# Will this change to a Trainium2 kernel pass its check?

The kernel runs 3 model parts in a row (fastc, vitl, phimoe) on the 8 cores of one Trainium2 chip. It is written with Tile and Bass and kept as a source tree under src/, which a build step joins into one file. The check builds it, runs it in the instruction-level simulator with the race detector on, and compares the outputs with a reference. The source before the change passes.

## The change

~~~diff
--- a/src/fastc/config.py
+++ b/src/fastc/config.py
@@ -12,6 +12,9 @@
 SCALE = 0.125
 W_F1UP = Weight("w_f1up", "fastc_w_f1up", D, HID, "cols", 4)
 W_F1DOWN = Weight("w_f1down", "fastc_w_f1down", HID, D, "rows", 4)
+W_Q = Weight("w_q", "fastc_w_q", D, D)
+W_K = Weight("w_k", "fastc_w_k", D, D)
+W_V = Weight("w_v", "fastc_w_v", D, D)
 W_O = Weight("w_o", "fastc_w_o", D, D)
 W_PW1 = Weight("w_pw1", "fastc_w_pw1", D, 2 * D)
 W_PW2 = Weight("w_pw2", "fastc_w_pw2", D, D)
@@ -19,15 +22,6 @@
 W_F2DOWN = Weight("w_f2down", "fastc_w_f2down", HID, D, "rows", 4)
 FFN1 = dict(tag="f1", gain="g_f1", bias="b_f1", up=W_F1UP, b_up="b_f1up", down=W_F1DOWN, b_down="b_f1down", n=WIN)
 FFN2 = dict(tag="f2", gain="g_f2", bias="b_f2", up=W_F2UP, b_up="b_f2up", down=W_F2DOWN, n=OUT)
-EARLY = [("g_f1", 4), ("b_f1", 4), ("b_f1up", 16), ("b_f1down", 4), ("g_a", 4), ("b_a", 4), ("b_qk", 1)]
+EARLY = [("g_f1", 4), ("b_f1", 4), ("b_f1up", 16), ("b_f1down", 4), ("g_a", 4), ("b_a", 4), ("b_qk", 8)]
 LATE = [("b_o", 4), ("g_c", 4), ("b_c", 4), ("b_pw1", 8), ("taps", 36), ("g_dw", 4), ("b_dw", 4), ("b_pw2", 4), ("g_f2", 4), ("b_f2", 4), ("b_f2up", 16)]
-ALL8 = ("core_a", "core_b", "hbm")
-SHARDS = {
-    "fastc_w_q": (None, ALL8),
-    "fastc_w_k": (None, ALL8),
-    "fastc_w_v": (None, ALL8),
-    "fastc_b_q": (ALL8,),
-    "fastc_b_k": (ALL8,),
-    "fastc_b_v": (ALL8,),
-}
 
--- a/src/fastc/ffn.py
+++ b/src/fastc/ffn.py
@@ -25,7 +25,7 @@
     half, xh = k.tile("half_b"), k.tile("xh")
     for m in range(c.CH):
         nc.vector.tensor_scalar(half[:, m : m + 1], k.col(f["b_down"], m), 0.5, None, OP.mult)
-        nc.gpsimd.tensor_scalar(xh[:, m, :], x[:, m, :], half[:, m : m + 1], None, OP.add)
+        nc.vector.tensor_scalar(xh[:, m, :], x[:, m, :], half[:, m : m + 1], None, OP.add)
     ps = [banks.next() for _ in range(c.CH)]
     for j in range(c.HID // 128):
         for m in range(c.CH):
--- a/src/fastc/load.py
+++ b/src/fastc/load.py
@@ -20,7 +20,7 @@
     ])
 def vectors(k, group, names, engine):
     get = lambda n: [(0, 0, params.whole(k.src(f"fastc_{n}")))]
-    row = lambda n, col: (0, col, k.src(f"fastc_{n}").rearrange("(o p) -> o p", o=1))
+    row = lambda n, col: (0, col, k.src(f"fastc_{n}").rearrange("(h d) -> h d", d=c.HEAD))
     special = {"b_qk": [row("b_q", 0), row("b_k", c.HEAD)], "taps": [(0, 0, k.src("fastc_taps").rearrange("j (c p) -> (j c) p", p=128))]}
     params.load(k, group, names, {n: special[n] if n in special else get(n) for n, _ in names}, engine)
 def rows(k):
@@ -31,14 +31,11 @@
 def early_weights(k):
     c.W_F1UP.load(k, range(2, 4))
     c.W_F1DOWN.load(k)
-    w = k.tile("w_qkv")
-    parts = [(w[:, :, i * 64 : i * 64 + 64], k.src(f"fastc_w_{n}").rearrange("(c p) n -> p c n", p=128)) for i, n in enumerate("qkv")]
-    k.stream.load([w], parts)
-def middle_weights(k):
-    for weight in (c.W_O, c.W_PW1, c.W_PW2, c.W_F2UP):
+    for weight in (c.W_V, c.W_Q, c.W_K):
         weight.load(k)
-def last_weights(k):
-    c.W_F2DOWN.load(k)
+def late_weights(k):
+    for weight in (c.W_O, c.W_PW1, c.W_PW2, c.W_F2UP, c.W_F2DOWN):
+        weight.load(k)
 def turn_window(k, ring):
     nc, tok, x0 = k.nc, k.tile("x_tok"), k.tile("x0")
     n = c.HALF
--- a/src/fastc/plan.py
+++ b/src/fastc/plan.py
@@ -14,19 +14,22 @@
         Buf("h_f1", wide(c.WIN), BF16, "f1", "f1"),
         Buf("hid_f1", [P, c.HID // P, c.WIN], BF16, "f1", "f1"),
         Buf("h_own", wide(c.OWN), BF16, "qkv", "qkv"),
-        Buf("h_all", [P, 8, c.CH, c.OWN], BF16, "start", "qkv"),
-        Buf("h_a", [P, c.CH, c.FIRST_B], BF16, "qkv", "qkv"),
-        Buf("cos_n", [P, 2, 10, 32], BF16, "start", "qkv"),
-        Buf("cos_r", [P, 2, 10, 4, 32], BF16, "qkv", "qkv"),
-        Buf("cos_t", [P, 2, 8, c.OWN], BF16, "qkv", "qkv"),
-        Buf("swap", [P, P], BF16, "qkv", "qkv"),
+        Buf("cos_n", [P, 2, 2, 32], BF16, "start", "qkv"),
+        Buf("cos_r", [P, 2, 2, 4, 32], BF16, "f1", "qkv"),
+        Buf("cos_t", [P, 2, c.OWN], BF16, "f1", "qkv"),
+        Buf("swap", [P, P], BF16, "f1", "qkv"),
+        Buf("w_qk", [P, c.CH, 8, P], BF16, "f1", "qkv"),
         Buf("qk", [P, 8, c.OWN], BF16, "qkv", "qkv"),
         Buf("qk_c", [P, 3, c.OWN], BF16, "qkv", "qkv"),
         Buf("qk_s", [P, 3, c.OWN], BF16, "qkv", "qkv"),
+        Buf("qk_own", [P, 8, c.OWN], BF16, "qkv", "attn"),
+        Buf("v_own_b", [P, c.D], BF16, "qkv", "attn"),
+        Buf("v_own_a", [c.A, c.D], BF16, "qkv", "attn"),
+        Buf("v_got_a", [c.A, 8, c.HEAD], BF16, "f1", "attn"),
         Buf("q_aug", [P, c.TOKENS], BF16, "f1", "attn"),
         Buf("k_aug", [P, c.TOKENS], BF16, "f1", "attn"),
         Buf("v_ext", [P, 10, c.HEAD + 1], BF16, "f1", "attn"),
-        Buf("bv_row", [P, c.HEAD], BF16, "start", "qkv"),
+        Buf("bv_row", [P, c.D], BF16, "start", "qkv"),
         Buf("mix_nat", [P, 1408], BF16, "f1", "mix"),
         Buf("mix_win", [P, 8, c.WIN], BF16, "mix", "mix"),
         Buf("mix_got", [P, 9, c.WIN], BF16, "start", "mix"),
@@ -49,10 +52,9 @@
         Buf("y0_a", [c.A, c.D], BF16, "leave", "v_mix"),
         Buf("y0_all_b", [P, 8, c.D], BF16, "leave", "v_mix"),
         Buf("y0_all_a", [c.A, 8, c.D], BF16, "leave", "v_mix"),
-        Buf("w_qkv", [P, c.CH, 192], BF16, "start", "qkv"),
     ]
-    for w, last in ((c.W_F1UP, "f1"), (c.W_F1DOWN, "f1"), (c.W_O, "mix"), (c.W_PW1, "conv"), (c.W_PW2, "conv"), (c.W_F2UP, "f2"), (c.W_F2DOWN, "leave")):
-        out += weight_bufs(w, "attn" if w is c.W_F2DOWN else "start", last, BF16)
+    for w, last in ((c.W_F1UP, "f1"), (c.W_F1DOWN, "f1"), (c.W_Q, "qkv"), (c.W_K, "qkv"), (c.W_V, "qkv"), (c.W_O, "mix"), (c.W_PW1, "conv"), (c.W_PW2, "conv"), (c.W_F2UP, "f2"), (c.W_F2DOWN, "leave")):
+        out += weight_bufs(w, "start" if last in ("f1", "qkv") else "attn", last, BF16)
     out += params.plan("early", c.EARLY, "start", "f1", "qkv") + params.plan("late", c.LATE, "start", "qkv", "f2")
     for tag, n, first, last in (("f1", c.WIN, "f1", "f1"), ("a", c.WIN, "qkv", "qkv"), ("c", c.WIN, "conv", "conv"), ("dw", c.OUT, "conv", "conv"), ("f2", c.OUT, "f2", "f2")):
         out += norm.plan(tag, c.CH, n, first, last)
--- a/src/fastc/qkv.py
+++ b/src/fastc/qkv.py
@@ -1,9 +1,9 @@
 from src.common import norm
-from src.common.consts import swap_halves
-from src.common.project import held_rows, held_weights
+from src.common.project import held_rows
 from src.common.types import ACT, OP, P
 from src.fastc import config as c
-CHUNKS = ((0, 3), (3, 6), (6, 8))
+GROUPS = ((0, 3), (3, 6), (6, 8))
+PARTS = (("b", c.A, c.B), ("a", 0, c.A))
 def constants(k):
     nc, q_aug, k_aug = k.nc, k.tile("q_aug"), k.tile("k_aug")
     nc.gpsimd.memset(q_aug[c.HEAD :, :], 0.0)
@@ -11,46 +11,55 @@
     nc.gpsimd.memset(k_aug[c.HEAD : c.HEAD + 1, :], 1.0)
     nc.gpsimd.memset(k.tile("v_ext")[:, :, c.HEAD : c.HEAD + 1], 1.0)
     nc.gpsimd.memset(k.tile("mix_nat")[:], 0.0)
-def spread(k, x, bank):
-    nc, own, al = k.nc, k.tile("h_own"), k.tile("h_all")
+def weights(k):
+    for at, w in ((0, c.W_Q), (c.HEAD, c.W_K)):
+        src = k.tile(f"{w.name}0")[:].rearrange("p c (h d) -> p c h d", d=c.HEAD)
+        k.nc.gpsimd.tensor_copy(k.tile("w_qk")[:, :, :, at : at + c.HEAD], src)
+def landing(k):
+    return [k.tile(n) for n in ("q_aug", "k_aug", "v_ext", "v_got_a")]
+def normed(k, x, bank):
+    nc, own = k.nc, k.tile("h_own")
     cen, rstd = norm.feature_norm(k, "a", x, bank, k.tile("mean512"))
     for at, src, n in ((0, c.HALO, c.A), (c.A, c.WIN_A + c.HALO, c.B)):
         r = rstd[:, src : src + n].unsqueeze(1).to_broadcast([P, c.CH, n])
         nc.vector.tensor_tensor(own[:, :, at : at + n], cen[:, :, src : src + n], r, OP.mult)
     for i in range(c.CH):
         nc.vector.tensor_scalar(own[:, i, :], own[:, i, :], k.col("g_a", i), k.col("b_a", i), OP.mult, OP.add)
-    k.exchange.everywhere(al[:], own[:], "R p c t -> S p R c t")
-def project(k, ring):
-    nc, al, w = k.nc, k.tile("h_all"), k.tile("w_qkv")
-    qk, qc, qs, table, swap = (k.tile(n) for n in ("qk", "qk_c", "qk_s", "cos_t", "swap"))
-    q_aug, k_aug, v = k.tile("q_aug"), k.tile("k_aug"), k.tile("v_ext")
-    swap_halves(k, swap, 32)
-    for lo, hi in CHUNKS:
-        n = (hi - lo) * c.OWN
-        view = lambda ps: ps[:, 0:n].rearrange("p (r t) -> p r t", t=c.OWN)
+def values(k, ring):
+    nc, own = k.nc, k.tile("h_own")
+    for part, at, n in PARTS:
         ps = ring.next()
-        first = held_weights(k, view(ps), w, lambda j: al[:, lo:hi, j, :], 0, 128)
-        lo or k.stream.gate(first)
-        nc.scalar.activation(qk[:, lo:hi, :], view(ps), ACT.Identity, bias=k.col("b_qk"))
+        held_rows(k, ps[0:n, :], lambda j: own[:, j, at : at + n], lambda j: c.W_V.at(k, j, 0, c.D), c.CH)
+        nc.vector.tensor_tensor(k.tile(f"v_own_{part}")[:], ps[0:n, :], k.tile("bv_row")[0:n, :], OP.add)
+def keys_and_queries(k, ring):
+    nc, own, w, table = k.nc, k.tile("h_own"), k.tile("w_qk"), k.tile("cos_t")
+    qk, qc, qs, out = (k.tile(n) for n in ("qk", "qk_c", "qk_s", "qk_own"))
+    for lo, hi in GROUPS:
+        n = hi - lo
+        view = lambda ps: ps[:, 0 : n * c.OWN].rearrange("p (r t) -> p r t", t=c.OWN)
+        ps = ring.next()
+        for h in range(lo, hi):
+            held_rows(k, view(ps)[:, h - lo, :], lambda j: w[:, j, h, :], lambda j: own[:, j, :], c.CH)
+        for h in range(lo, hi):
+            nc.scalar.activation(qk[:, h, :], view(ps)[:, h - lo, :], ACT.Identity, bias=k.col("b_qk", h))
         turned = ring.next()
-        nc.tensor.matmul(view(turned), lhsT=swap[:], rhs=qk[:, lo:hi, :], start=True, stop=True)
-        cut = lambda t: t[:, 0 : hi - lo, :]
-        nc.vector.tensor_tensor(cut(qc), qk[:, lo:hi, :], table[:, 0, lo:hi, :], OP.mult)
-        nc.vector.tensor_tensor(cut(qs), view(turned), table[:, 1, lo:hi, :], OP.mult)
-        for at, out in ((0, q_aug), (c.HEAD, k_aug)):
-            a, b = (t[at : at + c.HEAD, 0 : hi - lo, :] for t in (qc, qs))
-            for start, n_tok, own in ((0, c.A, slice(0, c.A)), (c.FIRST_B, c.B, slice(c.A, c.OWN))):
-                dst = out[0 : c.HEAD, start + n_tok * lo : start + n_tok * hi].rearrange("p (r t) -> p r t", t=n_tok)
-                nc.vector.tensor_tensor(dst, a[:, :, own], b[:, :, own], OP.add)
-    h_a = k.tile("h_a")
-    for j in range(c.CH):
-        nc.vector.tensor_copy(h_a[:, j, :].rearrange("p (r t) -> p r t", t=c.A), al[:, :, j, 0 : c.A])
-    bias = k.tile("bv_row")[:].unsqueeze(1).to_broadcast([P, 5, c.HEAD])
-    for b0 in (0, 5):
-        ps = ring.next()
-        for b in range(b0, b0 + 5):
-            at = (b - b0) * c.HEAD
-            tokens = lambda j: h_a[:, j, b * 128 : b * 128 + 128] if b < 2 else al[:, b - 2, j, c.A :]
-            held_rows(k, ps[:, at : at + c.HEAD], tokens, lambda j: w[:, j, 128:], c.CH)
-        nc.vector.tensor_tensor(v[:, b0 : b0 + 5, 0 : c.HEAD], ps[:, 0 : 5 * c.HEAD].rearrange("p (b d) -> p b d", d=c.HEAD), bias, OP.add)
+        nc.tensor.matmul(view(turned), lhsT=k.tile("swap")[:], rhs=qk[:, lo:hi, :], start=True, stop=True)
+        wide = lambda i: table[:, i, :].unsqueeze(1).to_broadcast([P, n, c.OWN])
+        nc.vector.tensor_tensor(qc[:, 0:n, :], qk[:, lo:hi, :], wide(0), OP.mult)
+        nc.vector.tensor_tensor(qs[:, 0:n, :], view(turned), wide(1), OP.mult)
+        nc.vector.tensor_tensor(out[:, lo:hi, :], qc[:, 0:n, :], qs[:, 0:n, :], OP.add)
+def send(k):
+    qk, v = k.tile("qk_own"), k.tile("v_ext")
+    heads = lambda t: t[:].rearrange("p (s d) -> p s d", d=c.HEAD)
+    pairs = [(v[:, 2:10, 0 : c.HEAD], heads(k.tile("v_own_b"))), (k.tile("v_got_a")[:], heads(k.tile("v_own_a")))]
+    for name, at in (("q_aug", 0), ("k_aug", c.HEAD)):
+        for part, first, n in PARTS:
+            start = c.FIRST_B if part == "b" else 0
+            dst = k.tile(name)[0 : c.HEAD, start : start + 8 * n].rearrange("p (r t) -> p r t", t=n)
+            pairs.append((dst, qk[at : at + c.HEAD, :, first : first + n]))
+    k.exchange.turn_over(pairs, "R p S t -> S p R t")
+def place(k):
+    v, got = k.tile("v_ext"), k.tile("v_got_a")
+    src = got[:].rearrange("p (b r) d -> p b r d", r=4)
+    return [k.nc.gpsimd.tensor_copy(v[r * c.A : r * c.A + c.A, 0:2, 0 : c.HEAD], src[:, :, r, :]) for r in range(4)][0]
 
--- a/src/fastc/rope.py
+++ b/src/fastc/rope.py
@@ -1,24 +1,29 @@
+from concourse import bass
+from src.common.consts import swap_halves
 from src.common.types import BF16, OP
 from src.fastc import config as c
 def load(k):
     nat = k.tile("cos_n")
-    copies = [(nat[:, i, :, :], k.src(f"fastc_{n}").rearrange("(b p) d -> p b d", p=128)) for i, n in enumerate(("cos", "sin"))]
+    pid = k.nc.sync.partition_id()
+    copies = []
+    for i, name in enumerate(("cos", "sin")):
+        src = k.src(f"fastc_{name}")
+        copies.append((nat[0 : c.A, i, 0, :], src[bass.ds(pid * c.A, c.A), :]))
+        copies.append((nat[:, i, 1, :], src[bass.ds(pid * c.B + c.FIRST_B, c.B), :]))
     k.stream.load([nat], copies)
-def make(k, ring):
-    nc, nat, rep, table = k.nc, k.tile("cos_n"), k.tile("cos_r"), k.tile("cos_t")
-    for g in range(4):
-        nc.gpsimd.tensor_copy(rep[:, 0, :, g, :], nat[:, 0, :, :])
-        nc.gpsimd.tensor_scalar(rep[:, 1, :, g, :], nat[:, 1, :, :], 1.0 if g % 2 else -1.0, None, OP.mult)
+def copies(k):
+    nc, nat, rep = k.nc, k.tile("cos_n"), k.tile("cos_r")
+    swap_halves(k, k.tile("swap"), 32)
+    for n, b in ((c.A, 0), (c.B, 1)):
+        for g in range(4):
+            nc.gpsimd.tensor_copy(rep[0:n, 0, b, g, :], nat[0:n, 0, b, :])
+            nc.gpsimd.tensor_scalar(rep[0:n, 1, b, g, :], nat[0:n, 1, b, :], 1.0 if g % 2 else -1.0, None, OP.mult)
+def turn(k, ring):
+    nc, rep, table = k.nc, k.tile("cos_r"), k.tile("cos_t")
+    ps = ring.next(BF16)
     for i in range(2):
-        for b0 in range(0, 10, 5):
-            ps = ring.next(BF16)
-            for b in range(b0, b0 + 5):
-                at = (b - b0) * 128
-                nc.tensor.transpose(ps[:, at : at + 128], rep[:, i, b, :, :].rearrange("p g d -> p (g d)"), k.tile("eye")[:])
-            for b in range(b0, b0 + 5):
-                at = (b - b0) * 128
-                if b < 2:
-                    nc.vector.tensor_copy(table[:, i, 4 * b : 4 * b + 4, 0 : c.A], ps[:, at : at + 128].rearrange("p (r a) -> p r a", a=c.A))
-                else:
-                    nc.vector.tensor_copy(table[:, i, b - 2, c.A :], ps[:, at : at + 128])
+        for b, n, at in ((0, c.A, 0), (1, c.B, c.A)):
+            out = ps[:, i * c.OWN + at : i * c.OWN + at + n]
+            nc.tensor.transpose(out, rep[0:n, i, b, :, :].rearrange("p g d -> p (g d)"), k.tile("eye")[0:n, 0:n])
+    nc.vector.tensor_copy(table[:].rearrange("p i t -> p (i t)"), ps[:, 0 : 2 * c.OWN])
 
--- a/src/main.py
+++ b/src/main.py
@@ -1,9 +1,8 @@
-from src.fastc import config as f_config
 from src.phimoe import config as p_config
 from src.schedule import run
 from src.vitl import config as v_config
 def input_shard_spec():
-    return {**f_config.SHARDS, **v_config.SHARDS, **p_config.SHARDS}
+    return {**v_config.SHARDS, **p_config.SHARDS}
 def tile_stack_fastc_vitl_phimoe_kernel(tc, ins, outs):
     run(tc, ins, outs)
 
--- a/src/schedule.py
+++ b/src/schedule.py
@@ -49,23 +49,27 @@
     f_load.rows(k)
     f_load.vectors(k, "late", f_config.LATE, k.nc.sync)
     f_conv.edges(k)
-    f_load.middle_weights(k)
     consts.make(k)
     f_load.turn_window(k, low)
     ar.enter("f1")
-    k.exchange.open(k.tile("h_all"))
+    k.exchange.open(*f_qkv.landing(k))
     f_qkv.constants(k)
+    f_rope.copies(k)
     hid = f_ffn.hidden(k, k.tile("x0"), f_config.FFN1, high, low, 2, lambda: turn(k, "early", high))
+    f_qkv.weights(k)
+    f_rope.turn(k, low)
     f_ffn.down(k, k.tile("x0"), k.tile("x1"), f_config.FFN1, hid, high)
     ar.enter("qkv")
-    f_qkv.spread(k, k.tile("x1"), high)
+    f_qkv.normed(k, k.tile("x1"), high)
+    f_qkv.values(k, low)
+    f_qkv.keys_and_queries(k, low)
+    f_qkv.send(k)
     turn(k, "late", low)
-    f_rope.make(k, low)
+    warm(k, 10, 3)
+    ar.enter("attn")
+    k.stream.gate(f_qkv.place(k))
     f_conv.diagonals(k)
-    warm(k, 20, 3)
-    f_qkv.project(k, high)
-    ar.enter("attn")
-    f_load.last_weights(k)
+    f_load.late_weights(k)
     v_load.first(k)
     k.exchange.open(k.tile("mix_got"))
     f_attend.run(k)
~~~

## Review

The change moves the head split of attention from gathered activations to an exchange of q, k and v. This look asks where exchange and gate are defined.

~~~text
$ grep -rnE 'def (turn_over|everywhere|open|gate|load|enter|leave|exchange|next|held_rows|held_weights|swap_halves|warm|turn|tile|whole|plan|weight_bufs|at)\b' src
src/common/params.py:3:def plan(group, vectors, load, turned, last):
src/common/params.py:10:def load(k, group, vectors, sources, engine=None):
src/common/params.py:21:def turn(k, group, bank):
src/common/params.py:27:def whole(ap):
src/common/flags.py:4:    def enter(self, names):
src/common/norm.py:5:def plan(tag, chunks, n, first, last):
src/common/warm.py:1:def warm(k, count, bank):
src/common/arena.py:18:def weight_bufs(w, first, last, dtype):
src/common/arena.py:46:    def enter(self, stage):
src/common/arena.py:49:    def tile(self, name):
src/common/arena.py:63:    def next(self, dtype=F32):
src/common/stream.py:9:    def gate(self, inst):
src/common/stream.py:11:    def load(self, tiles, copies, engine=None):
src/common/stream.py:29:    def load(self, k, which=None):
src/common/stream.py:35:    def at(self, k, chunk, lo, hi):
src/common/project.py:1:def held_weights(k, out, w, x, m0, m1):
src/common/project.py:6:def held_rows(k, out, x, w, chunks):
src/common/consts.py:4:def plan(first, last):
src/common/consts.py:21:def swap_halves(k, out, half):
src/common/attention.py:136:    def turn(self, g):
src/common/attention.py:150:def plan(tag, units, keys, first, last):
src/common/exchange.py:6:    def open(self, *landing):
src/common/exchange.py:10:    def everywhere(self, out, src, pattern):
src/common/exchange.py:12:    def turn_over(self, pairs, pattern):
src/common/context.py:14:    def tile(self, name):
src/build.py:158:def load(name):
src/fastc/rope.py:3:def load(k):
~~~

The search showed exchange.py, stream.py, arena.py and params.py holding the shared mechanisms. This look asks how exchange.py opens landing tiles and which semaphores turn_over uses.

~~~text
$ cat -n src/common/exchange.py | sed -n '1,60p'
1	from contextlib import ExitStack
2	from src.common.types import GROUPS
3	class Exchange:
4	    def __init__(self, tc):
5	        self.tc, self.stack, self.cc, self.landing = tc, None, None, []
6	    def open(self, *landing):
7	        assert self.cc is None
8	        self.stack, self.landing = ExitStack(), [t[:] for t in landing]
9	        self.cc = self.stack.enter_context(self.tc.collective(replica_groups=GROUPS, shared_outs=self.landing, sems=1))
10	    def everywhere(self, out, src, pattern):
11	        return self.send([(out, src)], repeat=pattern)
12	    def turn_over(self, pairs, pattern):
13	        return self.send(pairs, rearrange=pattern)
14	    def send(self, pairs, **how):
15	        (recv,) = self.cc.sems
16	        inc = sum(self.cc.remote_dma_broadcast_einops(out, src, remote_sem=recv, **how) for out, src in pairs)
17	        self.cc.wait_inc(recv, inc, acquire=self.landing)
18	        self.stack.close()
19	        self.cc = None
~~~

The printed lines did not yet show what a gate does to later loads. This look asks how stream.py orders loads after a gate and on which engine queue the loads go.

~~~text
$ cat -n src/common/stream.py | sed -n '1,60p'
1	from concourse import mybir
2	from src.common.types import P
3	LANES = 12
4	SYNC = mybir.DependencyInfo(mybir.DependencyClass.Sync, mybir.DependencyReason.DATA)
5	class Stream:
6	    def __init__(self, tc):
7	        self.tc, self.nc, self.turn, self.after = tc, tc.nc, 0, None
8	        self.lanes = [tc.alloc_semaphore(f"stream{i}") for i in range(LANES)]
9	    def gate(self, inst):
10	        self.after = inst
11	    def load(self, tiles, copies, engine=None):
12	        engine = engine or self.nc.sync
13	        lane = self.lanes[self.turn % LANES]
14	        self.turn += 1
15	        done = {}
16	        with self.tc.tile_critical(name=f"load_{tiles[0].tensor.name if hasattr(tiles[0], 'tensor') else self.turn}", done=done) as section:
17	            for dst, src in copies:
18	                engine.dma_start(dst, src).then_inc(lane, 16)
19	            done[(lane, 16 * len(copies))] = [t[:] for t in tiles]
20	        if self.after is not None:
21	            self.tc.add_manual_dep(section, self.after.ins.name, SYNC, reason="stream gate")
22	class Weight:
23	    def __init__(self, name, source, rows, cols, axis="cols", pieces=1, part=P):
24	        self.name, self.source, self.axis, self.pieces, self.part = name, source, axis, pieces, part
25	        self.chunks, self.cols = rows // part, cols
26	        self.step = (cols if axis == "cols" else self.chunks) // pieces
27	    def shape(self):
28	        return [self.part, self.chunks, self.step] if self.axis == "cols" else [self.part, self.step, self.cols]
29	    def load(self, k, which=None):
30	        src = k.src(self.source).rearrange("(c p) n -> p c n", p=self.part)
31	        for i in range(self.pieces) if which is None else which:
32	            at = slice(i * self.step, (i + 1) * self.step)
33	            tile = k.tile(f"{self.name}{i}")
34	            k.stream.load([tile], [(tile[:], src[:, :, at] if self.axis == "cols" else src[:, at, :])])
35	    def at(self, k, chunk, lo, hi):
36	        if self.axis == "cols":
37	            i = lo // self.step
38	            return k.tile(f"{self.name}{i}")[:, chunk, lo - i * self.step : hi - i * self.step]
39	        i = chunk // self.step
40	        return k.tile(f"{self.name}{i}")[:, chunk - i * self.step, lo:hi]
~~~

The last results showed that stream.py hands out 12 semaphore lanes in turn, and that exchange.py waits on one receive semaphore. An open hazard is lane reuse in a shifted load order. The change sizes several tiles in plan.py by constants whose values the diff did not show. This look asks for the values of A, B, OWN, WIN, CH and the pieces of each weight in src/fastc/config.py.

~~~text
$ cat -n src/fastc/config.py | sed -n '1,40p'
1	from src.common.stream import Weight
2	D, HID, HEADS, HEAD = 512, 2048, 8, 64
3	CH = D // 128
4	TOKENS, A, B, HALO, TAPS = 1280, 32, 128, 4, 9
5	FIRST_B = 8 * A
6	OWN = A + B
7	WIN_A, WIN_B = A + 2 * HALO, B + 2 * HALO
8	WIN = WIN_A + WIN_B
9	B0 = WIN_A
10	OUT = WIN - 2 * HALO
11	HALF = WIN // 2
12	SCALE = 0.125
13	W_F1UP = Weight("w_f1up", "fastc_w_f1up", D, HID, "cols", 4)
14	W_F1DOWN = Weight("w_f1down", "fastc_w_f1down", HID, D, "rows", 4)
15	W_O = Weight("w_o", "fastc_w_o", D, D)
16	W_PW1 = Weight("w_pw1", "fastc_w_pw1", D, 2 * D)
17	W_PW2 = Weight("w_pw2", "fastc_w_pw2", D, D)
18	W_F2UP = Weight("w_f2up", "fastc_w_f2up", D, HID, "cols", 4)
19	W_F2DOWN = Weight("w_f2down", "fastc_w_f2down", HID, D, "rows", 4)
20	FFN1 = dict(tag="f1", gain="g_f1", bias="b_f1", up=W_F1UP, b_up="b_f1up", down=W_F1DOWN, b_down="b_f1down", n=WIN)
21	FFN2 = dict(tag="f2", gain="g_f2", bias="b_f2", up=W_F2UP, b_up="b_f2up", down=W_F2DOWN, n=OUT)
22	EARLY = [("g_f1", 4), ("b_f1", 4), ("b_f1up", 16), ("b_f1down", 4), ("g_a", 4), ("b_a", 4), ("b_qk", 1)]
23	LATE = [("b_o", 4), ("g_c", 4), ("b_c", 4), ("b_pw1", 8), ("taps", 36), ("g_dw", 4), ("b_dw", 4), ("b_pw2", 4), ("g_f2", 4), ("b_f2", 4), ("b_f2up", 16)]
24	ALL8 = ("core_a", "core_b", "hbm")
25	SHARDS = {
26	    "fastc_w_q": (None, ALL8),
27	    "fastc_w_k": (None, ALL8),
28	    "fastc_w_v": (None, ALL8),
29	    "fastc_b_q": (ALL8,),
30	    "fastc_b_k": (ALL8,),
31	    "fastc_b_v": (ALL8,),
32	}
~~~

The exchange lines name tc.collective, remote_dma_broadcast_einops and wait_inc but not what they guard. This look asks where the libraries define them, together with tile_critical and add_manual_dep.

~~~text
$ grep -rnE 'def (collective|remote_dma_broadcast_einops|wait_inc|tile_critical|add_manual_dep|manual_schedule|alloc_semaphore|partition_id)\b' lib/concourse
(library or docs, not printed)
~~~

The last results placed the tile-level collective in tile.py at line 2266. This look asks how it orders the landing tiles against their earlier users, on this core and on the other cores.

~~~text
$ cat -n lib/concourse/tile.py | sed -n '2262,2341p'
(library or docs, not printed)
~~~

This look asks how _collective_alloc orders landing tiles with earlier and interleaved accesses such as the memsets of constants.

~~~text
$ cat -n lib/concourse/tile.py | sed -n '2341,2420p'
(library or docs, not printed)
~~~

The same lines did not show what acquire does after the receive count is met. This look asks how wait_inc in tile.py at line 727 treats the acquired tiles.

~~~text
$ cat -n lib/concourse/tile.py | sed -n '727,800p'
(library or docs, not printed)
~~~

The landing lines showed that, outside HBM pairs, the barrier's first step carries the landing tiles; the wait_inc lines showed that whatever this core later reads from or writes to the acquired tiles has to follow what the peers send, and a write of this core to an SBUF write block that those tiles share follows it as well. This look asks which pages in docs/ describe the done argument, semaphores reused by several loads, or landing tiles of a collective.

~~~text
$ grep -rnE 'done=|tile_critical|shared_outs|acquire|semaphore race|add_manual_dep' docs
(library or docs, not printed)
~~~

Among the hits of the search in 02-tile.md are lines 86, 87 and 140. This look asks how tiles at reused offsets wait and what done= guarantees for lanes that sections share.

~~~text
$ cat -n docs/trainium-docs/programming-models/02-tile.md | sed -n '78,157p'
(library or docs, not printed)
~~~

The page showed that an increment that a section's own body makes on a semaphore listed in done= is held back while the previous section on it has not reached its count. The sharp point is constants: it writes column HEAD of v_ext after open, next to columns 0 to HEAD - 1, which peers write in rows 2 to 9; wait_inc spoke of an SBUF write block. This look asks in the simulator and Tile library sources where a write block or partial write enters ordering or the race detector.

~~~text
$ grep -rnE '[Ww]rite[- _]?block|WRITE_BLOCK|read-modify-write|partial write' lib/concourse
(library or docs, not printed)
~~~

The search showed a comment at ring_reducescatter.py line 307 on stores sharing a 4-byte SBUF word. v_ext rows are 65 two-byte cells, 130 bytes, so a ones cell can share a word with received cells. This look asks what that comment says happens when a compute-engine store and a DMA write share a 4-byte SBUF word, to judge the ones column of v_ext beside received rows.

~~~text
$ cat -n lib/concourse/kernels/custom_comms/ring_reducescatter.py | sed -n '290,340p'
(library or docs, not printed)
~~~

The last lines showed that a compute-engine store and a DMA write to disjoint bytes of one 4-byte SBUF word can drop bytes on trn2. The landing tile v_ext has 130-byte rows and its ones column is set after open. The question put to the run is whether the detector counts that memset and a peer's write as unordered.

## Verdict

1. The change gathers q, k and v per head instead of h_own; the landing tiles become q_aug, k_aug, v_ext and v_got_a.
2. Before, h_all was the landing tile, and constants, which runs after open, touched other tiles. Now constants writes v_ext[:, :, 64] with a GpSimd memset while the landing is open.
3. A v_ext row is 65 * 2 = 130 bytes. Row 2 ends with its ones cell at bytes 388 to 389; row 3, which a peer writes, starts at 390. Both lie in word 388 to 391. Row 3's last received cell, 516 to 517, shares a word with its ones cell, 518 to 519.
4. ring_reducescatter.py lines 305 to 309 say that on trn2 such a compute-engine store and DMA write can drop one writer's bytes. The entry signal is traced before the memset, and wait_inc orders this core's later accesses of the acquired tiles, so no line read orders a peer's write after the memset. This weighs most: likely a data race.
5. The q_aug and k_aug memsets start at partition 64, and received data ends at 63: closed.
6. Lane reuse: by 02-tile.md line 157, an increment that a section's own body makes on a semaphore listed in done= is held back while the previous section on it has not reached its count; stream.py lists each lane there: closed.
7. Open: arena space after the moved weights, the reuse of qk_own and v_own bytes after the send, and f_conv.diagonals after the first place copy.

Forecast: data race.

## The check

~~~text
tile_stack_fastc_vitl_phimoe.py: 43 modules, 1464 lines
E   concourse.bass_interp.WorkerRaceCondition: Worker process crashed during simulation: 1 (exit code 1), 2 (exit code 1), 3 (exit code 1), 4 (exit code 1), 5 (exit code 1), 7 (exit code 1), 8 (exit code 1)
E   Worker 1 raised bass_rust.RaceCondition: Multi-core race on v_ext_312: prior op issued by core 0, current op issued by core 5 (detected on core 0)
E   WRITE(v_ext_312) without proper synchronization with prior op WRITE(v_ext_312) which is core 0 Pool instruction #11, but this WRITE is only synchronized with core 0 Pool instructions through #5.
E   The two writes touch different bytes of one aligned 4-byte SBUF block, which the hardware read-modify-writes as a unit.
E   Prior Instruction I-320 :  PL Memset wait:S[Pool_88]>=5 out=[dt.bfloat16@v_ext_312_set+64:[[650, 128], [65, 10]]] mode=Const constant=16256  layer=timed_kernel
E   Current Instruction I-699 :  PL RemoteDMABroadcastHostgenTriggerAnt wait:S[monotonic_255]>=R[Pool_monotonic_255_cnt] out=[dt.bfloat16@v_ext_312_set+130:[[650, 128], [65, 8], [1, 64]]] in=[dt.bfloat16@v_own_b_628_set:[[512, 128], [1, 512]]] contiguous_bytes=128 remote_sem=113 remote_sem_name=collective_0_88 local_sem_update=SyncUpdate(sync_type='semaphore', id=138, ant_name='DMAHOSTGEN1_88', update_mode='sem-add-imm', update_value=16, update_reg=None) src_stride_d=128 src_stride_i=262144 src_stride_j=0 dst_stride_s=130 dst_stride_i=262144 dst_stride_j=0 dim_i=128 dim_j=1 dst_shared=False cce=0 cce_dtype=0 replica_group_size=8 port_peer_only=False  layer=timed_kernel
E   Prior WRITE AP: PhysicalAccessPattern(ap=[[650, 128], [65, 10]], offset=64, dtype=dt.bfloat16, dynamic_ap_info=None, memref='v_ext_312', memsetref='v_ext_312_set', shape_register=None, bass_ap=None)
E   Current WRITE AP: PhysicalAccessPattern(ap=[[650, 128], [1, 64]], offset=455, dtype=dt.bfloat16, dynamic_ap_info=None, memref='v_ext_312', memsetref='v_ext_312_set', shape_register=None, bass_ap=None)
E   Shadow view of prior WRITE:65
E   Shadow view of current WRITE:511
E   Prior Instruction Traceback:
E     File "test_sim_stack_fastc_vitl_phimoe.py", line 1161, in test_tile_stack_fastc_vitl_phimoe
E       _rtest()
E     File "test_sim_stack_fastc_vitl_phimoe.py", line 867, in test_tile_stack_fastc_vitl_phimoe
E       _ret = tile_stack_fastc_vitl_phimoe_kernel(tc, ins, outs)
E     File "src/main.py:7, in tile_stack_fastc_vitl_phimoe_kernel
E       schedule__run(tc, ins, outs)
E     File "src/schedule.py:38, in schedule__run
E       schedule__fastc(k)
E     File "src/schedule.py:56, in schedule__fastc
E       fastc_qkv__constants(k)
E     File "src/fastc/qkv.py:12, in fastc_qkv__constants
E       nc.gpsimd.memset(k.tile("v_ext")[:, :, fastc_config__HEAD : fastc_config__HEAD + 1], 1.0)
E   Current Instruction Traceback:
E     File "test_sim_stack_fastc_vitl_phimoe.py", line 1161, in test_tile_stack_fastc_vitl_phimoe
E       _rtest()
E     File "test_sim_stack_fastc_vitl_phimoe.py", line 867, in test_tile_stack_fastc_vitl_phimoe
E       _ret = tile_stack_fastc_vitl_phimoe_kernel(tc, ins, outs)
E     File "src/main.py:7, in tile_stack_fastc_vitl_phimoe_kernel
E       schedule__run(tc, ins, outs)
E     File "src/schedule.py:38, in schedule__run
E       schedule__fastc(k)
E     File "src/schedule.py:66, in schedule__fastc
E       fastc_qkv__send(k)
E     File "src/fastc/qkv.py:60, in fastc_qkv__send
E       k.exchange.turn_over(pairs, "R p S t -> S p R t")
E     File "src/common/exchange.py:13, in turn_over
E       return self.send(pairs, rearrange=pattern)
E     File "src/common/exchange.py:16, in send
E       inc = sum(self.cc.remote_dma_broadcast_einops(out, src, remote_sem=recv, **how) for out, src in pairs)
...
E       trigger = self.tc.nc.gpsimd.remote_dma_broadcast_einops(
E     File "concourse/bass.py", line 830, in remote_dma_broadcast_einops
E   (The other workers' errors are in this exception's `raised`, and on stderr.)
1 failed
~~~

## Finding the cause

The run answered that the detector counts the two writes as unordered: the memset of v_ext at qkv.py line 12 and a peer's send at qkv.py line 60 share 4-byte blocks. This look asks in which order the changed src/schedule.py now opens the landing tiles and sets the constants.

~~~text
$ cat -n src/schedule.py | sed -n '43,76p'
43	    low, high, one = Ring(ar, [0, 1, 2, 3]), Ring(ar, [4, 5, 6, 7]), Ring(ar, [7])
44	    f_load.first_weights(k)
45	    f_load.window(k)
46	    f_load.vectors(k, "early", f_config.EARLY, k.nc.scalar)
47	    f_load.early_weights(k)
48	    f_rope.load(k)
49	    f_load.rows(k)
50	    f_load.vectors(k, "late", f_config.LATE, k.nc.sync)
51	    f_conv.edges(k)
52	    consts.make(k)
53	    f_load.turn_window(k, low)
54	    ar.enter("f1")
55	    k.exchange.open(*f_qkv.landing(k))
56	    f_qkv.constants(k)
57	    f_rope.copies(k)
58	    hid = f_ffn.hidden(k, k.tile("x0"), f_config.FFN1, high, low, 2, lambda: turn(k, "early", high))
59	    f_qkv.weights(k)
60	    f_rope.turn(k, low)
61	    f_ffn.down(k, k.tile("x0"), k.tile("x1"), f_config.FFN1, hid, high)
62	    ar.enter("qkv")
63	    f_qkv.normed(k, k.tile("x1"), high)
64	    f_qkv.values(k, low)
65	    f_qkv.keys_and_queries(k, low)
66	    f_qkv.send(k)
67	    turn(k, "late", low)
68	    warm(k, 10, 3)
69	    ar.enter("attn")
70	    k.stream.gate(f_qkv.place(k))
71	    f_conv.diagonals(k)
72	    f_load.late_weights(k)
73	    v_load.first(k)
74	    k.exchange.open(k.tile("mix_got"))
75	    f_attend.run(k)
76	    ar.enter("mix")
~~~

The output names the v_ext memset at qkv.py line 12 and the Pool count 5 up to which the peer's write is ordered. This look asks which tiles constants writes, so that moving it ahead of open can be judged whole.

~~~text
$ cat -n src/fastc/qkv.py | sed -n '1,22p'
1	from src.common import norm
2	from src.common.project import held_rows
3	from src.common.types import ACT, OP, P
4	from src.fastc import config as c
5	GROUPS = ((0, 3), (3, 6), (6, 8))
6	PARTS = (("b", c.A, c.B), ("a", 0, c.A))
7	def constants(k):
8	    nc, q_aug, k_aug = k.nc, k.tile("q_aug"), k.tile("k_aug")
9	    nc.gpsimd.memset(q_aug[c.HEAD :, :], 0.0)
10	    nc.gpsimd.memset(k_aug[c.HEAD :, :], 0.0)
11	    nc.gpsimd.memset(k_aug[c.HEAD : c.HEAD + 1, :], 1.0)
12	    nc.gpsimd.memset(k.tile("v_ext")[:, :, c.HEAD : c.HEAD + 1], 1.0)
13	    nc.gpsimd.memset(k.tile("mix_nat")[:], 0.0)
14	def weights(k):
15	    for at, w in ((0, c.W_Q), (c.HEAD, c.W_K)):
16	        src = k.tile(f"{w.name}0")[:].rearrange("p c (h d) -> p c h d", d=c.HEAD)
17	        k.nc.gpsimd.tensor_copy(k.tile("w_qk")[:, :, :, at : at + c.HEAD], src)
18	def landing(k):
19	    return [k.tile(n) for n in ("q_aug", "k_aug", "v_ext", "v_got_a")]
20	def normed(k, x, bank):
21	    nc, own = k.nc, k.tile("h_own")
22	    cen, rstd = norm.feature_norm(k, "a", x, bank, k.tile("mean512"))
~~~

The docstring read earlier said that, outside HBM pairs, the first barrier step carries the shared landing tiles, without the code that does it. This look asks in tile.py, after line 2420, what that first signal waits for before peers may write.

~~~text
$ cat -n lib/concourse/tile.py | sed -n '2420,2499p'
(library or docs, not printed)
~~~

These lines showed that, outside HBM pairs, the first entry signal carries all landing tiles in release=; the schedule listing showed that line 55 opens ahead of the memsets at line 56. The question for this patch is whether setting the constants before open orders the ones column before each peer's write.

The message names the v_ext memset, Pool instruction 11 of core 0, from qkv.py line 12, and core 5's write from qkv.py line 60. That write is ordered behind core 0's Pool instructions through 5, short of the memset. schedule.py line 55 opens the exchange first; its first entry signal (tile.py lines 2482 to 2492) names the landing tiles in release=, outside HBM pairs, and constants is traced behind it, at line 56. With 65-cell rows counted from v_ext's first, core 5's write begins at cell 455, the start of row 7, byte 910, while row 6's ones cell is cell 454, byte 908. Both lie in the block from 908 to 911. The change set this off by making v_ext a landing tile while constants stayed behind open.

~~~diff
--- a/src/schedule.py
+++ b/src/schedule.py
@@ -52,8 +52,8 @@
     consts.make(k)
     f_load.turn_window(k, low)
     ar.enter("f1")
+    f_qkv.constants(k)
     k.exchange.open(*f_qkv.landing(k))
-    f_qkv.constants(k)
     f_rope.copies(k)
     hid = f_ffn.hidden(k, k.tile("x0"), f_config.FFN1, high, low, 2, lambda: turn(k, "early", high))
     f_qkv.weights(k)
~~~

The entry signal will wait for the memsets of q_aug, k_aug and v_ext, so peers' writes follow them and this race should go. The check likely passes; what remains unread is the arena space, which the build accepted, and the later order of sends and loads.

~~~text
tile_stack_fastc_vitl_phimoe.py: 43 modules, 1464 lines
Relative error of output 0 in the simulator: 3.958e-03
Relative error of output 1 in the simulator: 4.674e-03
Relative error of output 2 in the simulator: 5.963e-03
1 passed
~~~

The fix was run again with one part left out at a time (lines of the changed kernel):
- src/schedule.py:55: needed; without it: E   concourse.bass_interp.WorkerFailure: Worker process crashed during simulation: 1 (exit code 1), 2 (exit code 1), 3 (exit code 1), 4 (exit code 1), 5 (exit code 1), 8 (exit code 1)
- src/schedule.py:56: needed; without it: E   concourse.bass_interp.WorkerRaceCondition: Worker process crashed during simulation: 1 (exit code 1), 3 (exit code 1), 4 (exit code 1), 5 (exit code 1), 6 (exit code 1), 7 (exit code 1), 8 (exit c

## Why

The change made v_ext a landing tile, while src/schedule.py still called f_qkv.constants after exchange.open. In the failing run core 5's write of v_ext was ordered behind core 0's Pool instructions only through #5, and the memset from src/fastc/qkv.py line 12 was #11. In rows of 65 two-byte cells, ones cell 454 and core 5's first cell 455 lie in one aligned 4-byte block, hence RaceCondition. With constants called ahead of open the check passed; with the later call kept as well, WorkerRaceCondition came again. The whole call moved, so the message, not these runs, singles out the v_ext memset.

In these runs, a memset of v_ext's ones column traced after open raced with a peer's write into the same 4-byte block; the check passed while v_ext was no landing tile, and with the memset traced ahead of open.

Read before the verdict: src/common/exchange.py:1-60, src/common/stream.py:1-60, src/fastc/config.py:1-40, lib/concourse/tile.py:2262-2341, lib/concourse/tile.py:2341-2420, lib/concourse/tile.py:727-800, docs/trainium-docs/programming-models/02-tile.md:78-157, lib/concourse/kernels/custom_comms/ring_reducescatter.py:290-340.
